# Will this change to a Trainium2 kernel pass its check?

The kernel runs 3 model parts in a row (internlm, longf, tinymoe) on the 8 cores of one Trainium2 chip. It is written with Tile and Bass and kept as a source tree under src/, which a build step joins into one file. The check builds it, runs it in the instruction-level simulator with the race detector on, and compares the outputs with a reference. The source before the change passes.

## The change

~~~diff
--- a/src/internlm/attend.py
+++ b/src/internlm/attend.py
@@ -37,7 +37,7 @@
     softmax.turned(k, u, where(k, u)[2], where(k, u)[4], k.nc.scalar)
 def mix_pe(k, u):
     i = ORDER[u // GROUP]
-    free = [(k.s.ve, i + 1), (k.s.me, u) if u else (k.s.gp, 3)]
+    free = [(k.s.ve, i + 1), *([(k.s.me, u)] if u else [])]
     softmax.mix_pe(k, u, k.bank[7][:, 0:128], [k.t.v[:, j] for j in range(i + 1)], free)
 def mixed_dve(k, u):
     i, g = ORDER[u // GROUP], u % GROUP
--- a/src/internlm/output.py
+++ b/src/internlm/output.py
@@ -2,20 +2,18 @@
 from src.internlm.config import BLOCKS, CHUNKS, FIRST, MIX0_IN, MIX_IN, OWN, UNITS, block
 def next_bank(k, b):
     return k.bank[5 + b][:, 0:128]
-def next_pe(k, j, free):
+def next_pe(k, j, b, free):
     pe, t, s = k.nc.tensor, k.t, k.s
-    k.stream.wait(pe, "xo", "wo_next", "wo_rest")
-    for b in range(2):
-        pe.wait_ge(*free[b])
-        pe.matmul(next_bank(k, b), block(t.xo[:, j], b), t.ident, start=True, stop=False, skip_group_check=True)
-    pe.wait_ge(getattr(s, f"x1t{j}"), MIX_IN)
-    for b in range(2):
-        accumulate(pe, next_bank(k, b), ((block(t.wo[:, c], b), t.mixT[:, j, c // 2, c % 2]) for c in range(CHUNKS)), new=False).then_inc(s.ob, 1)
-def next_dve(k, j, n):
-    dve, s = k.nc.vector, k.s
-    for b in range(2):
-        dve.wait_ge(s.ob, 2 * n + b + 1)
-        dve.tensor_copy(k.t.yT[:, j, b], next_bank(k, b)).then_inc(s.yb0, 1)
+    if j == b == 0:
+        k.stream.wait(pe, "xo", "wo_next", "wo_rest")
+    pe.wait_ge(*free)
+    pe.matmul(next_bank(k, b), block(t.xo[:, j], b), t.ident, start=True, stop=False, skip_group_check=True)
+    if b == 0:
+        pe.wait_ge(getattr(s, f"x1t{j}"), MIX_IN)
+    accumulate(pe, next_bank(k, b), ((block(t.wo[:, c], b), t.mixT[:, j, c // 2, c % 2]) for c in range(CHUNKS)), new=False).then_inc(s.ob, 1)
+def next_dve(k, j, b):
+    k.nc.vector.wait_ge(k.s.ob, 2 * j + b + 1)
+    k.nc.vector.tensor_copy(k.t.yT[:, j, b], next_bank(k, b)).then_inc(k.s.yb0, 1)
 def rest_block(k, b):
     return k.bank[1][:, 256 * (b - 2) : 256 * (b - 1)]
 def rest_begin_pe(k):
--- a/src/internlm/plan.py
+++ b/src/internlm/plan.py
@@ -32,10 +32,11 @@
         if h == 0:
             load("x1", rows_of_x(k, 1))
     load("wq", half(t.wq, "w_q", 0), half(t.wq, "w_q", 1))
+    load("x2", rows_of_x(k, 2))
+    by_tile = lambda n: ins["internlm_" + n].rearrange("(i p) e -> p i e", p=128)
+    load("turn", (t.cs[:, 0], by_tile("cos")), (t.cs[:, 1], by_tile("sin")))
 def load_more(k):
-    by_tile = lambda n: k.ins["internlm_" + n].rearrange("(i p) e -> p i e", p=128)
-    k.stream.load("turn", (k.t.cs[:, 0], by_tile("cos")), (k.t.cs[:, 1], by_tile("sin")))
-    for i in range(2, TILES):
+    for i in range(3, TILES):
         k.stream.load(f"x{i}", rows_of_x(k, i))
 def load_output(k):
     t, x, w = k.t, k.ins["internlm_x"], k.ins["internlm_w_o"].rearrange("(c p) n -> p c n", p=128)
--- a/src/longf/attend.py
+++ b/src/longf/attend.py
@@ -31,7 +31,7 @@
     return k.bank[7 - 4 * (u % 2)][0:64, 0:128]
 def mix_pe(k, u):
     t, h, n = where(u)
-    free = [(k.s.me, max(u - 1, FIRST_UNIT))]
+    free = [(k.s.gp, 3)] if u == FIRST_UNIT else [(k.s.me, max(u - 1, FIRST_UNIT))]
     softmax.mix_pe(k, u, mix_bank(k, u), [k.t.vv[:, j, 64 * h : 64 * h + 64] for j in range(n // 128)], free)
 def mixed_dve(k, u):
     t, h, n = where(u)
--- a/src/longf/handover.py
+++ b/src/longf/handover.py
@@ -2,16 +2,16 @@
 from src.common.routes import IDS, order, rank
 from src.internlm.config import tile_of
 from src.longf.config import HALO, LOCAL_TILE, LOCAL_TOKEN, MATES, PARTS, X_IN, X_OUT
-def block(k, arm, j, b, n):
+def block(k, arm, j, b):
     g, t, s, me = k.nc.gpsimd, k.t, k.s, rank(arm)
-    g.wait_ge(s.yb0, n + 1)
+    g.wait_ge(s.yb0, 2 * j + b + 1)
     l, m, lo = LOCAL_TILE[me // MATES][tile_of(me // MATES, j)], me % MATES, 64 * (me % 2)
     part = (t.lx[lo : lo + 64, l, 4 + m // 2], t.yT[0:64, j, b], lo) if b else (t.lx[:, l, m], t.yT[:, j, b], 0)
     send_all(g, arm, {peer: [part] for peer in order(me)[::2]}, getattr(s, f"x2r{l}{b}"), s.x2s)
-def halo(k, arm):
+def halo(k, arm, n):
     g, t, s, me = k.nc.gpsimd, k.t, k.s, rank(arm)
-    g.wait_ge(s.ld, 1)
-    g.wait_ge(s.la, 1)
+    g.wait_ge(s.ld, n)
+    g.wait_ge(s.la, n)
     inner = [(t.kk[:, 0, 256:384], t.kk[:, 0, 128:256], 0), (t.kk[0:64, 1, 256:384], t.kk[0:64, 1, 128:256], 0), (t.vv[:, 2], t.vv[:, 1], 0)]
     send_all(g, arm, {me ^ 4: inner}, s.x2h, s.x2hs)
 def own(k, arm):
--- a/src/longf/plan.py
+++ b/src/longf/plan.py
@@ -17,21 +17,21 @@
 LOCAL = "lk lq ld la xl wj lo st pr rs ct xb xf xt xv up ge dn dc dd zz yb".split()
 REMOTE = [*(f"x2r{l}{b}" for l in range(2) for b in range(2)), "x2h", *(f"x{n}{r}" for n in ("3r", "4b") for r in range(4)), "x4r", "y1r"]
 SENT = ["x2s", "x2hs", "x3s", "x4s", "x4bs", "y1s"]
-def load_heads(k):
+def heads(k):
+    loads = []
     for dst, n in ((k.t.wk2, "w_k"), (k.t.wq2, "w_q"), (k.t.wv2, "w_v")):
         rows = k.ins["longf_" + n].rearrange("(m r) n -> r m n", r=QUARTER)
-        ends = [(dst[64 * a : 64 * a + 64, 4:6], rows[128:QUARTER, a::2]) for a in range(2)]
-        k.stream.load("heads_" + n, (dst[:, 0:4], rows[0:128]), *ends)
+        parts = [(dst[:, 0:4], rows[0:128]), *((dst[64 * a : 64 * a + 64, 4:6], rows[128:QUARTER, a::2]) for a in range(2))]
+        loads += [(j, *part) for j, part in zip(k.stream.book("heads_" + n, len(parts)), parts)]
+    return loads
+def load_small(k):
+    row = lambda n, lo, hi: k.ins["longf_" + n][lo:hi].unsqueeze(0)
     parts = ((B_V, "b_v", 0, 192), (B_Q, "b_q", 0, 192), (B_K, "b_k", 0, 128), (B_3 + 64, "b_k", 128, 192))
-    k.stream.load("biases", *((k.t.rows[64:65, at : at + hi - lo], k.ins["longf_" + n][lo:hi].unsqueeze(0)) for at, n, lo, hi in parts))
-def load_small(k):
-    t, ins = k.t, k.ins
-    row = lambda n, lo, hi: ins["longf_" + n][lo:hi].unsqueeze(0)
-    half = lambda n, h: row(n, HALF * h, HALF * h + HALF).to_broadcast([64, HALF])
-    k.stream.load("bo", (t.rows[0:1, 768:1536], row("b_o", 0, 768)))
-    k.stream.load("vec", *((t.vec[64 * h : 64 * h + 64, j], half(n, h)) for j, n in enumerate(("g_a", "b_a", "g_m", "b_m")) for h in range(2)))
-    k.stream.load("bup", (t.rows[0:1, 0:768], row("b_up", 0, 768)))
-    k.stream.load("bdown", (t.rows[32:33, 0:768], row("b_down", 0, 768)))
+    k.stream.load("biases", *((k.t.rows[64:65, at : at + hi - lo], row(n, lo, hi)) for at, n, lo, hi in parts))
+    for name, n, part, at in (("bo", "b_o", 0, 768), ("bup", "b_up", 0, 0), ("bdown", "b_down", 32, 0)):
+        k.stream.load(name, (k.t.rows[part : part + 1, at : at + 768], row(n, 0, 768)))
+    both = lambda n: k.ins["longf_" + n].rearrange("(h n) -> h n", h=2).unsqueeze(1).to_broadcast([2, 64, HALF])
+    k.stream.load("vec", *((k.t.vec[:, j], both(n)) for j, n in enumerate(("g_a", "b_a", "g_m", "b_m"))))
 def load_rows(k, name, dst, source):
     src = k.ins["longf_" + source].rearrange("(c p) n -> p c n", p=128)
     k.stream.load(name, *((dst[:, c], src[:, c]) for c in range(6)), cut=SHORT)
--- a/src/longf/project.py
+++ b/src/longf/project.py
@@ -1,15 +1,14 @@
 from src.common.matmul import accumulate
 from src.common.types import ACT, ALU
 from src.longf.config import B_3, B_K, B_Q, B_V, CHUNKS, PARTS, SCALE, X_IN
-ORDER = (1, 0)
 KBANK, QBANK = (5, 2), (6, 3)
 def join_pool(k):
     g, t = k.nc.gpsimd, k.t
     k.stream.wait(g, "heads_w_q", "heads_w_k")
     for n, w in enumerate((t.wq2, t.wk2)):
         g.tensor_copy(t.w3[:, :, 64 * n : 64 * n + 64], w[:, :, 128:192]).then_inc(k.s.wj, 1)
-def pe(k, n, free):
-    pe, t, s, l = k.nc.tensor, k.t, k.s, ORDER[n]
+def pe(k, n, l, free):
+    pe, t, s = k.nc.tensor, k.t, k.s
     if n == 0:
         k.stream.wait(pe, "heads_w_k", "heads_w_q", "heads_w_v", "biases")
         pe.wait_ge(s.wj, 2)
@@ -29,15 +28,15 @@
     last.then_inc(s.lk, 1)
     accumulate(pe, qacc[:, 0:128], ((t.wq2[:, c, 0:128], x[c]) for c in range(CHUNKS)), new=False)
     accumulate(pe, qacc[:, 128:320], ((x[c], t.wv2[:, c]) for c in range(CHUNKS)), new=False).then_inc(s.lq, 1)
-def dve(k, n):
-    dve, t, l, acc = k.nc.vector, k.t, ORDER[n], k.bank[KBANK[n]]
+def dve(k, n, l):
+    dve, t, acc = k.nc.vector, k.t, k.bank[KBANK[n]]
     here = slice(128 * l, 128 * l + 128)
     dve.wait_ge(k.s.lk, n + 1)
     dve.tensor_copy(t.kk[:, 0, here], acc[:, 0:128])
     dve.tensor_copy(t.kk[0:64, 1, here], acc[64:128, 128:256])
     dve.tensor_scalar(t.q[0:64, 1, here], acc[0:64, 128:256], SCALE, None, ALU.mult).then_inc(k.s.ld, 1)
-def act(k, n):
-    a, t, l, acc = k.nc.scalar, k.t, ORDER[n], k.bank[QBANK[n]]
+def act(k, n, l):
+    a, t, acc = k.nc.scalar, k.t, k.bank[QBANK[n]]
     a.wait_ge(k.s.lq, n + 1)
     a.activation(t.q[:, 0, 128 * l : 128 * l + 128], acc[:, 0:128], ACT.Copy, scale=SCALE)
     a.copy(t.vv[:, l], acc[:, 128:320]).then_inc(k.s.la, 1)
--- a/src/order/attention.py
+++ b/src/order/attention.py
@@ -12,13 +12,16 @@
         (first if rank(arm) < MATES else second)(k)
 def sp(k):
     plan.load(k)
-    mplan.load_small(k)
+    k.here = k.nc.sync.partition_id() == 0
     plan.load_more(k)
     plan.load_output(k)
-    k.here = k.nc.sync.partition_id() == 0
-    lplan.load_heads(k)
     plan.load_rest(k)
-    mplan.load_pieces(k, 0, 2)
+    heads_left = lplan.heads(k)
+    for n in range(6):
+        mplan.load_parts(k, 0, n, n + 1)
+        for part in heads_left[3 * n // 2 : 3 * (n + 1) // 2]:
+            k.stream.start(*part)
+    mplan.load_small(k)
     lplan.load_small(k)
 def pe(k):
     warm.ones_pe(k, 8, 6)
@@ -31,12 +34,10 @@
     project.pe(k, 0, 8, 16, ("wk", "wv"))
     project.pe(k, 1, 0, 16, ("wk", "wv"))
     project.pe(k, 0, 0, 16, ("wq",))
-    gates.pe(k)
     turn.pe(k, 2)
     project.pe(k, 1, 0, 16, ("wq",))
-    project.pe(k, 2, 0, 3)
+    project.pe(k, 2, 0, 8)
     heads.pe(k, 0)
-    project.pe(k, 2, 3, 8)
     turn.pe(k, 3)
     project.pe(k, 2, 8, 9)
     heads.pe(k, 1)
@@ -55,64 +56,67 @@
     project.pe(k, 3, 9, 12)
     attend.scores_pe(k, 2)
     attend.scores_pe(k, 3)
+    project.pe(k, 3, 12, 16)
     turn.pe(k, 4)
-    project.pe(k, 3, 12, 16)
-    project.pe(k, 4, 0, 4)
     attend.turn_pe(k, 2)
-    project.pe(k, 4, 4, 6)
+    project.pe(k, 4, 0, 2)
     attend.turn_pe(k, 3)
     attend.mix_pe(k, 2)
     heads.pe(k, 3)
+    project.pe(k, 4, 2, 6)
     attend.mix_pe(k, 3)
-    project.pe(k, 4, 6, 8)
     attend.scores_pe(k, 4)
     attend.scores_pe(k, 5)
-    project.pe(k, 4, 8, 10)
+    project.pe(k, 4, 6, 11)
     attend.scores_pe(k, 6)
     attend.scores_pe(k, 7)
-    project.pe(k, 4, 10, 12)
     attend.turn_pe(k, 4)
-    project.pe(k, 4, 12, 14)
+    project.pe(k, 4, 11, 14)
     attend.turn_pe(k, 5)
     attend.mix_pe(k, 4)
     project.pe(k, 4, 14, 16)
     attend.mix_pe(k, 5)
-    attend.turn_pe(k, 6)
-    attend.turn_pe(k, 7)
-    attend.mix_pe(k, 6)
-    attend.mix_pe(k, 7)
     by_half(k, k.nc.tensor, first_pe, second_pe)
 def first_pe(k):
     s = k.s
-    output.next_pe(k, 1, [(s.ex, 6), (s.ex, 6)])
-    heads.pe(k, 4)
-    output.next_pe(k, 0, [(s.yb0, 1), (s.yb0, 2)])
-    attend.scores_pe(k, 8)
-    attend.scores_pe(k, 9)
-    attend.turn_pe(k, 8)
-    lproject.pe(k, 0, (s.yb0, 4))
-    attend.mix_pe(k, 8)
-    attend.turn_pe(k, 9)
-    attend.mix_pe(k, 9)
-    lproject.pe(k, 1, (s.ex, 10))
-def second_pe(k):
-    s = k.s
+    for b in range(2):
+        output.next_pe(k, 0, b, (s.ex, 6))
+    for u in (6, 7):
+        attend.turn_pe(k, u)
+        attend.mix_pe(k, u)
     heads.pe(k, 4)
     attend.scores_pe(k, 8)
     attend.scores_pe(k, 9)
-    output.next_pe(k, 0, [(s.ex, 6), (s.ex, 6)])
+    for b in range(2):
+        output.next_pe(k, 1, b, (s.yb0, b + 1))
     attend.turn_pe(k, 8)
+    attend.mix_pe(k, 8)
     attend.turn_pe(k, 9)
+    lproject.pe(k, 0, 0, (s.yb0, 4))
+    attend.mix_pe(k, 9)
+    lproject.pe(k, 1, 1, (s.ex, 10))
+def second_pe(k):
+    s = k.s
+    for u in (6, 7):
+        attend.turn_pe(k, u)
+        attend.mix_pe(k, u)
+    heads.pe(k, 4)
+    attend.scores_pe(k, 8)
+    attend.scores_pe(k, 9)
+    output.next_pe(k, 0, 0, (s.ex, 6))
+    attend.turn_pe(k, 8)
     attend.mix_pe(k, 8)
+    output.next_pe(k, 0, 1, (s.ex, 6))
+    attend.turn_pe(k, 9)
     attend.mix_pe(k, 9)
-    lproject.pe(k, 0, (s.yb0, 2))
-    output.next_pe(k, 1, [(s.ld, 1), (s.la, 1)])
-    lproject.pe(k, 1, (s.ex, 10))
+    lproject.pe(k, 0, 1, (s.yb0, 2))
+    output.next_pe(k, 1, 0, (s.ld, 1))
+    output.next_pe(k, 1, 1, (s.la, 1))
+    lproject.pe(k, 1, 0, (s.ex, 10))
 def act(k):
     k.nc.scalar.preload_act_table_set("natural_log_exp_and_others")
     for i in range(3):
         norm.act(k, i)
-    gates.act(k)
     project.value_act(k, 0)
     norm.act(k, 3)
     heads.act(k, 0)
@@ -147,13 +151,17 @@
     attend.exp_act(k, 9)
     attend.turned_act(k, 8)
     attend.turned_act(k, 9)
-    for n in range(2):
-        lproject.act(k, n)
+    by_half(k, k.nc.scalar, first_act, second_act)
+def first_act(k):
+    lproject.act(k, 0, 0)
+    lproject.act(k, 1, 1)
+def second_act(k):
+    lproject.act(k, 0, 1)
+    lproject.act(k, 1, 0)
 def dve(k):
     for i in range(2):
         for b in range(2):
             turn.dve(k, i, b)
-    gates.diagonal_dve(k)
     project.products_dve(k, 0)
     turn.dve(k, 2, 0)
     turn.dve(k, 2, 1)
@@ -169,10 +177,10 @@
     attend.mixed_dve(k, 1)
     attend.max_dve(k, 2)
     attend.max_dve(k, 3)
-    turn.dve(k, 4, 0)
     project.products_dve(k, 3)
     project.sums(k, 3, 1, k.nc.vector)
     attend.weigh_dve(k, 2)
+    turn.dve(k, 4, 0)
     attend.weigh_dve(k, 3)
     turn.dve(k, 4, 1)
     attend.mixed_dve(k, 2)
@@ -193,53 +201,66 @@
     attend.mixed_dve(k, 7)
     by_half(k, k.nc.vector, first_dve, second_dve)
 def first_dve(k):
+    output.next_dve(k, 0, 0)
+    output.next_dve(k, 0, 1)
+    attend.mixed_dve(k, 6)
+    attend.mixed_dve(k, 7)
+    attend.max_dve(k, 8)
+    attend.max_dve(k, 9)
     output.next_dve(k, 1, 0)
-    output.next_dve(k, 0, 1)
+    attend.weigh_dve(k, 8)
+    output.next_dve(k, 1, 1)
+    attend.weigh_dve(k, 9)
+    attend.mixed_dve(k, 8)
+    lproject.dve(k, 0, 0)
+    attend.mixed_dve(k, 9)
+    gates.diagonal_dve(k)
+    lproject.dve(k, 1, 1)
+def second_dve(k):
+    attend.mixed_dve(k, 6)
+    attend.mixed_dve(k, 7)
     attend.max_dve(k, 8)
     attend.max_dve(k, 9)
     attend.weigh_dve(k, 8)
-    attend.weigh_dve(k, 9)
-    lproject.dve(k, 0)
-    attend.mixed_dve(k, 8)
-    attend.mixed_dve(k, 9)
-    lproject.dve(k, 1)
-def second_dve(k):
-    attend.max_dve(k, 8)
-    attend.max_dve(k, 9)
     output.next_dve(k, 0, 0)
-    attend.weigh_dve(k, 8)
     attend.weigh_dve(k, 9)
     attend.mixed_dve(k, 8)
+    output.next_dve(k, 0, 1)
     attend.mixed_dve(k, 9)
-    lproject.dve(k, 0)
+    lproject.dve(k, 0, 1)
+    gates.diagonal_dve(k)
+    output.next_dve(k, 1, 0)
     output.next_dve(k, 1, 1)
-    lproject.dve(k, 1)
+    lproject.dve(k, 1, 0)
 def pool(k):
     consts.pool(k)
     for i in range(3):
         for half in range(2):
             project.sums(k, i, half, k.nc.gpsimd)
-    project.sums(k, 3, 0, k.nc.gpsimd)
-    lproject.join_pool(k)
     for arm in k.nc.gpsimd.switch_core_id(n=IDS):
-        for i in (1, 2, 3):
-            gather.tile(k, arm, i)
+        gather.tile(k, arm, 1)
+        project.sums(k, 3, 0, k.nc.gpsimd)
+        gather.tile(k, arm, 2)
+        gather.tile(k, arm, 3)
         project.sums(k, 4, 0, k.nc.gpsimd)
+        lproject.join_pool(k)
         (first_pool if rank(arm) < MATES else second_pool)(k, arm)
         handover.own(k, arm)
 def first_pool(k, arm):
-    for n, (j, b) in enumerate(((1, 0), (1, 1), (0, 0), (0, 1))):
-        handover.block(k, arm, j, b, n)
+    handover.block(k, arm, 0, 0)
+    handover.block(k, arm, 0, 1)
     gather.first(k, arm)
-    handover.halo(k, arm)
+    handover.block(k, arm, 1, 0)
+    handover.block(k, arm, 1, 1)
     gather.tile(k, arm, 4)
+    handover.halo(k, arm, 2)
 def second_pool(k, arm):
     gather.first(k, arm)
-    handover.block(k, arm, 0, 0, 0)
-    handover.block(k, arm, 0, 1, 1)
+    handover.block(k, arm, 0, 0)
+    handover.block(k, arm, 0, 1)
     gather.tile(k, arm, 4)
-    handover.halo(k, arm)
-    handover.block(k, arm, 1, 0, 2)
-    handover.block(k, arm, 1, 1, 3)
+    handover.halo(k, arm, 1)
+    handover.block(k, arm, 1, 0)
+    handover.block(k, arm, 1, 1)
 PROGRAMS = (consts.act, sp, pool, pe, act, dve)
 
--- a/src/order/longf.py
+++ b/src/order/longf.py
@@ -1,12 +1,14 @@
 from src.internlm import output as first
 from src.longf import attend, handover, plan, scatter
+from src.tinymoe import gates
 from src.tinymoe import plan as mplan
 def sp(k):
     handover.out_sp(k)
     plan.load_output(k)
     plan.load_up(k)
-    mplan.load_pieces(k, 2, 4)
+    mplan.load_pieces(k, 1, 4)
 def pe(k):
+    gates.pe(k)
     first.rest_begin_pe(k)
     for u in (10, 11, 12):
         attend.scores_pe(k, u)
@@ -34,6 +36,7 @@
     for step, u in zip("xxtxttxxtxtt", (10, 11, 10, 12, 11, 12, 13, 14, 13, 15, 14, 15)):
         (attend.exp_act if step == "x" else attend.turned_act)(k, u)
 def dve(k):
+    gates.dve(k)
     steps = {"m": attend.max_dve, "w": attend.weigh_dve, "o": attend.mixed_dve}
     for step, u in zip("mmwmwowoommwmwowoo", (10, 11, 10, 12, 11, 10, 12, 11, 12, 13, 14, 13, 15, 14, 13, 15, 14, 15)):
         steps[step](k, u)
--- a/src/tinymoe/gates.py
+++ b/src/tinymoe/gates.py
@@ -1,4 +1,5 @@
 from src.common.types import ALU
+from src.internlm.config import UNITS
 from src.tinymoe.config import EXPERTS, TOKENS
 def diagonal_dve(k):
     dve, t, gp = k.nc.vector, k.t, k.s.gp
@@ -12,9 +13,10 @@
 def pe(k):
     pe, t, s = k.nc.tensor, k.t, k.s
     pe.wait_ge(s.gp, 2)
+    pe.wait_ge(s.me, UNITS)
     pe.matmul(k.bank[7][:, 0 : EXPERTS * TOKENS], t.ones[0:TOKENS, :], t.diag.rearrange("t e u -> t (e u)"), start=True, stop=True).then_inc(s.gq, 1)
-def act(k):
-    a, t, s = k.nc.scalar, k.t, k.s
-    a.wait_ge(s.gq, 1)
-    a.copy(t.gb.rearrange("p e t -> p (e t)"), k.bank[7][:, 0 : EXPERTS * TOKENS]).then_inc(s.gp, 1)
+def dve(k):
+    dve, t, s = k.nc.vector, k.t, k.s
+    dve.wait_ge(s.gq, 1)
+    dve.tensor_copy(t.gb.rearrange("p e t -> p (e t)"), k.bank[7][:, 0 : EXPERTS * TOKENS]).then_inc(s.gp, 1)
 
~~~

## Review

The diff reorders every engine program in src/order/attention.py, moves gates.pe to src/order/longf.py and changes counts waited on. From its hunks on dve and pool, this look asks in what order the unchanged lines of the act, dve and pool programs stand, above all whether mixed_dve for units 6 and 7 already has a place before by_half.

~~~text
$ cat -n src/order/attention.py | sed -n '108,187p'
108	    lproject.pe(k, 0, (s.yb0, 2))
109	    output.next_pe(k, 1, [(s.ld, 1), (s.la, 1)])
110	    lproject.pe(k, 1, (s.ex, 10))
111	def act(k):
112	    k.nc.scalar.preload_act_table_set("natural_log_exp_and_others")
113	    for i in range(3):
114	        norm.act(k, i)
115	    gates.act(k)
116	    project.value_act(k, 0)
117	    norm.act(k, 3)
118	    heads.act(k, 0)
119	    project.value_act(k, 1)
120	    norm.half_act(k, 0)
121	    heads.act(k, 1)
122	    norm.half_act(k, 1)
123	    attend.exp_act(k, 0)
124	    attend.exp_act(k, 1)
125	    norm.last_act(k)
126	    project.value_act(k, 2)
127	    attend.turned_act(k, 0)
128	    attend.turned_act(k, 1)
129	    heads.act(k, 2)
130	    attend.exp_act(k, 2)
131	    attend.exp_act(k, 3)
132	    project.value_act(k, 3)
133	    attend.turned_act(k, 2)
134	    attend.turned_act(k, 3)
135	    heads.act(k, 3)
136	    attend.exp_act(k, 4)
137	    attend.exp_act(k, 5)
138	    attend.turned_act(k, 4)
139	    attend.exp_act(k, 6)
140	    attend.exp_act(k, 7)
141	    attend.turned_act(k, 5)
142	    attend.turned_act(k, 6)
143	    attend.turned_act(k, 7)
144	    heads.act(k, 4)
145	    project.value_act(k, 4)
146	    attend.exp_act(k, 8)
147	    attend.exp_act(k, 9)
148	    attend.turned_act(k, 8)
149	    attend.turned_act(k, 9)
150	    for n in range(2):
151	        lproject.act(k, n)
152	def dve(k):
153	    for i in range(2):
154	        for b in range(2):
155	            turn.dve(k, i, b)
156	    gates.diagonal_dve(k)
157	    project.products_dve(k, 0)
158	    turn.dve(k, 2, 0)
159	    turn.dve(k, 2, 1)
160	    project.products_dve(k, 1)
161	    turn.dve(k, 3, 0)
162	    turn.dve(k, 3, 1)
163	    attend.max_dve(k, 0)
164	    attend.max_dve(k, 1)
165	    project.products_dve(k, 2)
166	    attend.weigh_dve(k, 0)
167	    attend.weigh_dve(k, 1)
168	    attend.mixed_dve(k, 0)
169	    attend.mixed_dve(k, 1)
170	    attend.max_dve(k, 2)
171	    attend.max_dve(k, 3)
172	    turn.dve(k, 4, 0)
173	    project.products_dve(k, 3)
174	    project.sums(k, 3, 1, k.nc.vector)
175	    attend.weigh_dve(k, 2)
176	    attend.weigh_dve(k, 3)
177	    turn.dve(k, 4, 1)
178	    attend.mixed_dve(k, 2)
179	    attend.mixed_dve(k, 3)
180	    attend.max_dve(k, 4)
181	    attend.max_dve(k, 5)
182	    attend.weigh_dve(k, 4)
183	    attend.max_dve(k, 6)
184	    attend.max_dve(k, 7)
185	    attend.weigh_dve(k, 5)
186	    attend.mixed_dve(k, 4)
187	    attend.weigh_dve(k, 6)
~~~

Those lines stop at weigh_dve(6) on line 187 and did not yet show mixed_dve for units 6 and 7. The dve hunk keeps mixed_dve(k, 7) as a context line before by_half and adds mixed_dve for 6 and 7 to both halves. This look asks whether both remain in the common part, and in what order pool ran.

~~~text
$ cat -n src/order/attention.py | sed -n '186,245p'
186	    attend.mixed_dve(k, 4)
187	    attend.weigh_dve(k, 6)
188	    attend.weigh_dve(k, 7)
189	    attend.mixed_dve(k, 5)
190	    project.products_dve(k, 4)
191	    project.sums(k, 4, 1, k.nc.vector)
192	    attend.mixed_dve(k, 6)
193	    attend.mixed_dve(k, 7)
194	    by_half(k, k.nc.vector, first_dve, second_dve)
195	def first_dve(k):
196	    output.next_dve(k, 1, 0)
197	    output.next_dve(k, 0, 1)
198	    attend.max_dve(k, 8)
199	    attend.max_dve(k, 9)
200	    attend.weigh_dve(k, 8)
201	    attend.weigh_dve(k, 9)
202	    lproject.dve(k, 0)
203	    attend.mixed_dve(k, 8)
204	    attend.mixed_dve(k, 9)
205	    lproject.dve(k, 1)
206	def second_dve(k):
207	    attend.max_dve(k, 8)
208	    attend.max_dve(k, 9)
209	    output.next_dve(k, 0, 0)
210	    attend.weigh_dve(k, 8)
211	    attend.weigh_dve(k, 9)
212	    attend.mixed_dve(k, 8)
213	    attend.mixed_dve(k, 9)
214	    lproject.dve(k, 0)
215	    output.next_dve(k, 1, 1)
216	    lproject.dve(k, 1)
217	def pool(k):
218	    consts.pool(k)
219	    for i in range(3):
220	        for half in range(2):
221	            project.sums(k, i, half, k.nc.gpsimd)
222	    project.sums(k, 3, 0, k.nc.gpsimd)
223	    lproject.join_pool(k)
224	    for arm in k.nc.gpsimd.switch_core_id(n=IDS):
225	        for i in (1, 2, 3):
226	            gather.tile(k, arm, i)
227	        project.sums(k, 4, 0, k.nc.gpsimd)
228	        (first_pool if rank(arm) < MATES else second_pool)(k, arm)
229	        handover.own(k, arm)
230	def first_pool(k, arm):
231	    for n, (j, b) in enumerate(((1, 0), (1, 1), (0, 0), (0, 1))):
232	        handover.block(k, arm, j, b, n)
233	    gather.first(k, arm)
234	    handover.halo(k, arm)
235	    gather.tile(k, arm, 4)
236	def second_pool(k, arm):
237	    gather.first(k, arm)
238	    handover.block(k, arm, 0, 0, 0)
239	    handover.block(k, arm, 0, 1, 1)
240	    gather.tile(k, arm, 4)
241	    handover.halo(k, arm)
242	    handover.block(k, arm, 1, 0, 2)
243	    handover.block(k, arm, 1, 1, 3)
244	PROGRAMS = (consts.act, sp, pool, pe, act, dve)
~~~

Yes: lines 192 and 193 run mixed_dve for units 6 and 7 before by_half on line 194, and the hunk keeps line 193, so with the added lines in first_dve and second_dve both units run twice. Hazards: surplus increments of the semaphore me, second reads of bank 7. What does src/internlm/attend.py's mixed_dve wait on, write and increment?

~~~text
$ cat -n src/internlm/attend.py | sed -n '1,60p'
1	from src.common import softmax
2	from src.internlm.config import FIRST, GROUP, ORDER, TILES
3	def where(k, u):
4	    i, g = ORDER[u // GROUP], u % GROUP
5	    if i == 0:
6	        return i, g, 128, k.bank[0][:, 128 * g : 128 * g + 128], k.bank16[4]
7	    if i < TILES - 1:
8	        return i, g, 128 * (i + 1), k.bank[5 + g], k.bank16[4]
9	    two = k.every[:, 0:2] if g == 0 else k.every[:, 2:4]
10	    return i, g, 640, two.rearrange("p b n -> p (b n)"), k.bank16[1 if g else 4]
11	def both(engine, u, sem):
12	    if ORDER[u // GROUP] == 0:
13	        engine.wait_ge(sem, (u | 1) + 1)
14	def scores_pe(k, u):
15	    i, g, n, s, _ = where(k, u)
16	    free = [] if g else [(k.s.ke, i + 1)]
17	    if i == 0:
18	        free += [(k.s.xe, 2 * TILES)]
19	    elif i < TILES - 1:
20	        free += [(k.s.ex, u - 1)] if u >= GROUP else []
21	    else:
22	        free += [(k.s.ve, TILES)] if g else [(k.s.ex, u)]
23	    q, keys = k.t.qkT[:, g, 128 * i : 128 * i + 128], k.t.qkT[:, 2]
24	    softmax.scores_pe(k, u, s, [(q, keys[:, lo : min(lo + 512, n)], lo) for lo in range(0, n, 512)], [(k.t.causal, n - 128)], free)
25	def max_dve(k, u):
26	    both(k.nc.vector, u, k.s.sc)
27	    softmax.max_dve(k, u, where(k, u)[3], where(k, u)[2])
28	def exp_act(k, u):
29	    both(k.nc.scalar, u, k.s.mx)
30	    softmax.exp_act(k, u, where(k, u)[3], where(k, u)[2])
31	def weigh_dve(k, u):
32	    softmax.weigh_dve(k, u, where(k, u)[2])
33	def turn_pe(k, u):
34	    free = [(k.s.ex, 9)] if u == 9 else [(k.s.te, u), (k.s.ke, 2 if u < GROUP else 3)]
35	    softmax.turn_pe(k, u, where(k, u)[2], where(k, u)[4], free)
36	def turned_act(k, u):
37	    softmax.turned(k, u, where(k, u)[2], where(k, u)[4], k.nc.scalar)
38	def mix_pe(k, u):
39	    i = ORDER[u // GROUP]
40	    free = [(k.s.ve, i + 1), (k.s.me, u) if u else (k.s.gp, 3)]
41	    softmax.mix_pe(k, u, k.bank[7][:, 0:128], [k.t.v[:, j] for j in range(i + 1)], free)
42	def mixed_dve(k, u):
43	    i, g = ORDER[u // GROUP], u % GROUP
44	    mix, mine = k.bank[7][:, 0:128], k.t.mine[:, i]
45	    if i == 0:
46	        softmax.mixed(k, u, mix.rearrange("e (d t) -> e d t", t=FIRST), mine.rearrange("e (d h t) -> e h d t", h=GROUP, t=FIRST)[:, g], k.nc.vector)
47	    else:
48	        softmax.mixed(k, u, mix, mine[:, 128 * g : 128 * g + 128], k.nc.vector)
~~~

The diff's mix_pe hunk calls softmax.mix_pe with a free list; its import gives the module's place. Which waits does src/common/softmax.py place before the mix matmuls overwrite the bank, and what do the weighing, turning and mixing steps wait on and increment?

~~~text
$ cat -n src/common/softmax.py | sed -n '1,60p'
1	from src.common.matmul import accumulate
2	from src.common.types import ACT, ALU, X
3	SECOND = 10
4	def ring(k, name, u, n):
5	    return getattr(k.t, name if u < SECOND else name + "2")[:, u % 2, 0:n]
6	def scores_pe(k, u, s, parts, masks, free):
7	    pe = k.nc.tensor
8	    for sem, value in free:
9	        pe.wait_ge(sem, value)
10	    todo = [(a, b, lo, True) for a, b, lo in parts] + [(k.t.ident, m, lo, False) for m, lo in masks]
11	    for n, (a, b, lo, new) in enumerate(todo):
12	        last = pe.matmul(s[:, lo : lo + b.shape[-1]], a, b, start=new, stop=n == len(todo) - 1, skip_group_check=True)
13	    last.then_inc(k.s.sc, 1)
14	def max_dve(k, u, s, n):
15	    k.nc.vector.wait_ge(k.s.sc, u + 1)
16	    k.nc.vector.tensor_reduce(k.t.stat[:, u, 0:1], s[:, 0:n], X, ALU.max, negate=True).then_inc(k.s.mx, 1)
17	def exp_act(k, u, s, n):
18	    act = k.nc.scalar
19	    if u >= 2:
20	        act.wait_ge(k.s.nm, u - 1)
21	    act.wait_ge(k.s.mx, u + 1)
22	    act.activation(ring(k, "p", u, n), s[:, 0:n], ACT.Exp, bias=k.t.stat[:, u, 0:1], accum_out=k.t.stat[:, u, 1:2]).then_inc(k.s.ex, 1)
23	def weigh_dve(k, u, n):
24	    dve = k.nc.vector
25	    dve.wait_ge(k.s.ex, u + 1)
26	    dve.reciprocal(k.t.stat[:, u, 2:3], k.t.stat[:, u, 1:2]).then_inc(k.s.rc, 1)
27	    if u >= 2:
28	        dve.wait_ge(k.s.pt, u - 1)
29	    dve.wait_ge(k.s.rc, u + 1)
30	    dve.tensor_scalar(ring(k, "pn", u, n), ring(k, "p", u, n), k.t.stat[:, u, 2:3], None, ALU.mult).then_inc(k.s.nm, 1)
31	def turn_pe(k, u, n, bank, free):
32	    pe = k.nc.tensor
33	    for sem, value in free:
34	        pe.wait_ge(sem, value)
35	    pe.wait_ge(k.s.nm, u + 1)
36	    for lo in range(0, n, 128):
37	        last = pe.transpose(bank[:, lo : lo + 128], ring(k, "pn", u, n)[:, lo : lo + 128], k.t.ident)
38	    last.then_inc(k.s.pt, 1)
39	def turned(k, u, n, bank, engine):
40	    if u >= 2:
41	        engine.wait_ge(k.s.pv, u - 1)
42	    engine.wait_ge(k.s.pt, u + 1)
43	    copy = engine.tensor_copy if engine is k.nc.vector else engine.copy
44	    copy(ring(k, "pT", u, n), bank[:, 0:n]).then_inc(k.s.te, 1)
45	def mix_pe(k, u, mix, values, free):
46	    pe = k.nc.tensor
47	    for sem, value in free:
48	        pe.wait_ge(sem, value)
49	    pe.wait_ge(k.s.te, u + 1)
50	    weights = ring(k, "pT", u, 128 * len(values))
51	    accumulate(pe, mix, ((v, weights[:, 128 * j : 128 * j + 128]) for j, v in enumerate(values))).then_inc(k.s.pv, 1)
52	def mixed(k, u, mix, dst, engine):
53	    engine.wait_ge(k.s.pv, u + 1)
54	    copy = engine.tensor_copy if engine is k.nc.vector else engine.copy
55	    copy(dst, mix).then_inc(k.s.me, 1)
~~~

Each mixed_dve waits pv for its unit, copies bank 7 into mine and adds one to me; mix_pe(9) waits me 9 and te 10. Two surplus copies take me to 10 before unit 8 is mixed. Who else waits on or increments the semaphore me anywhere, and does anything clear it?

~~~text
$ grep -rnE '\bs\.me\b|\.mine\b|"me"|\bORDER\b' src
src/internlm/config.py:7:ORDER = (1, 2, 3, 0, 4)
src/internlm/attend.py:2:from src.internlm.config import FIRST, GROUP, ORDER, TILES
src/internlm/attend.py:4:    i, g = ORDER[u // GROUP], u % GROUP
src/internlm/attend.py:12:    if ORDER[u // GROUP] == 0:
src/internlm/attend.py:39:    i = ORDER[u // GROUP]
src/internlm/attend.py:40:    free = [(k.s.ve, i + 1), (k.s.me, u) if u else (k.s.gp, 3)]
src/internlm/attend.py:43:    i, g = ORDER[u // GROUP], u % GROUP
src/internlm/attend.py:44:    mix, mine = k.bank[7][:, 0:128], k.t.mine[:, i]
src/internlm/gather.py:3:from src.internlm.config import FIRST, GROUP, MATES, MIX0_OUT, ORDER, OWN
src/internlm/gather.py:5:    k.nc.gpsimd.wait_ge(k.s.me, GROUP * (ORDER.index(i) + 1))
src/internlm/gather.py:11:    send_all(g, arm, {peer: [(to, t.mine[:, i], 0)] for peer in order(me) if peer // MATES == die}, getattr(s, f"x1t{j}"), s.x1s)
src/internlm/gather.py:15:    to, mine = t.mixT0[:, me].rearrange("e h t -> e (h t)"), t.mine[:, 0].rearrange("e (d n) -> e d n", n=GROUP * FIRST)
src/common/softmax.py:55:    copy(dst, mix).then_inc(k.s.me, 1)
src/longf/mlp.py:30:        pe.wait_ge(s.me, FIRST_UNIT + UNITS)
src/longf/project.py:4:ORDER = (1, 0)
src/longf/project.py:12:    pe, t, s, l = k.nc.tensor, k.t, k.s, ORDER[n]
src/longf/project.py:33:    dve, t, l, acc = k.nc.vector, k.t, ORDER[n], k.bank[KBANK[n]]
src/longf/project.py:40:    a, t, l, acc = k.nc.scalar, k.t, ORDER[n], k.bank[QBANK[n]]
src/longf/attend.py:34:    free = [(k.s.me, max(u - 1, FIRST_UNIT))]
src/longf/scatter.py:7:        g.wait_ge(s.me, FIRST_UNIT + UNITS)
src/longf/scatter.py:14:    k.nc.sync.wait_ge(k.s.me, FIRST_UNIT + UNITS)
~~~

Those lines also showed the old mix_pe(0) waiting gp 3, a count the diff moves to another phase with gates, while longf's mix_pe now waits it at FIRST_UNIT. Which lines increment and which wait on gp, and on gq, over the whole of src?

~~~text
$ grep -rnE 's\.gp\b|s\.gq\b|\bgp\b.*(wait|inc)|(wait_ge|then_inc)\(gp' src
src/tinymoe/gates.py:4:    dve, t, gp = k.nc.vector, k.t, k.s.gp
src/tinymoe/gates.py:7:    dve.tensor_copy(t.gtf, t.gt).then_inc(gp, 1)
src/tinymoe/gates.py:8:    dve.wait_ge(gp, 1)
src/tinymoe/gates.py:11:    last.then_inc(gp, 1)
src/tinymoe/gates.py:14:    pe.wait_ge(s.gp, 2)
src/tinymoe/gates.py:15:    pe.matmul(k.bank[7][:, 0 : EXPERTS * TOKENS], t.ones[0:TOKENS, :], t.diag.rearrange("t e u -> t (e u)"), start=True, stop=True).then_inc(s.gq, 1)
src/tinymoe/gates.py:18:    a.wait_ge(s.gq, 1)
src/tinymoe/gates.py:19:    a.copy(t.gb.rearrange("p e t -> p (e t)"), k.bank[7][:, 0 : EXPERTS * TOKENS]).then_inc(s.gp, 1)
src/internlm/attend.py:40:    free = [(k.s.ve, i + 1), (k.s.me, u) if u else (k.s.gp, 3)]
~~~

gp rises in gates.py lines 7, 11 and 19; me rises on softmax.py line 55 and the listed lines show no clear of it. ORDER gives units 6 and 7 tile 0 and units 8 and 9 tile 4. gather.py line 5 waits on me, and lines 11 and 15 read mine: at which count does each send start, relative to the second copies?

~~~text
$ cat -n src/internlm/gather.py | sed -n '1,45p'
1	from src.common.exchange import send_all
2	from src.common.routes import NEAR, order, rank
3	from src.internlm.config import FIRST, GROUP, MATES, MIX0_OUT, ORDER, OWN
4	def done(k, i):
5	    k.nc.gpsimd.wait_ge(k.s.me, GROUP * (ORDER.index(i) + 1))
6	def tile(k, arm, i):
7	    g, t, s, me = k.nc.gpsimd, k.t, k.s, rank(arm)
8	    done(k, i)
9	    die, j = divmod(i - 1, OWN)
10	    to = t.mixT[:, j, me].rearrange("e h t -> e (h t)")
11	    send_all(g, arm, {peer: [(to, t.mine[:, i], 0)] for peer in order(me) if peer // MATES == die}, getattr(s, f"x1t{j}"), s.x1s)
12	def first(k, arm):
13	    g, t, s, me = k.nc.gpsimd, k.t, k.s, rank(arm)
14	    done(k, 0)
15	    to, mine = t.mixT0[:, me].rearrange("e h t -> e (h t)"), t.mine[:, 0].rearrange("e (d n) -> e d n", n=GROUP * FIRST)
16	    send_all(g, arm, {peer: [(to, mine[:, peer // MATES], 0)] for peer in order(me)}, s.x1r0, s.x1s0, NEAR, 8)
17	def sent_first(k, engine):
18	    engine.wait_ge(k.s.x1s0, MIX0_OUT)
~~~

The same grep put MIX_IN's companions and ORDER in src/internlm/config.py, and the diff makes output.next_pe for j 0 precede the mixes of units 6 and 7 on PE in the first half. Which tile stands behind j on each half, so could that wait block on a gather that needs later mixes?

~~~text
$ cat -n src/internlm/config.py | sed -n '1,40p'
1	TOKENS, WIDTH, HEAD = 640, 2048, 128
2	TILES = 5
3	CHUNKS = 16
4	GROUP = 2
5	SCALE = 0.088388348
6	UNITS = TILES * GROUP
7	ORDER = (1, 2, 3, 0, 4)
8	MATES, OWN = 4, 2
9	FIRST = 64
10	RANGES = ((0, 192), (768, 320))
11	BLOCKS = 4
12	MIX0_IN, MIX_IN = 8 * 2, 4 * 4 + 4 * 2
13	MIX0_OUT, MIX_OUT = 8 * 2, OWN * 4 * 4 + OWN * 4 * 2
14	def block(ap, b):
15	    return ap[:, 128 * b : 128 * b + 128]
16	def tile_of(die, j):
17	    return 1 + OWN * die + j
18	def columns_of(rank):
19	    (a, n), (b, m) = RANGES
20	    return [(a + n * (rank % MATES), 0, n), (b + m * (rank % MATES), n, m)]
~~~

gather.tile starts at me 2, 4, 6 and 10 for tiles 1 to 4, gather.first at me 8; j names tiles 1 and 2 on die 0, so next_pe there needs no later mix. The surplus copies thus reach 10 before units 8 and 9. Next, the build risk: do book, called in the hunk on src/longf/plan.py, and load_parts and start, called in the sp hunk of src/order/attention.py, exist and with which arguments?

~~~text
$ grep -rnE 'def (load_parts|load_pieces|book|start|load|wait|by_half|first|second|ones_pe)\b|vec=|\bvec\b.*=' src
src/tinymoe/plan.py:39:def load_parts(k, j, lo, hi):
src/tinymoe/plan.py:47:def load_pieces(k, lo, hi):
src/internlm/plan.py:22:def load(k):
src/internlm/gather.py:12:def first(k, arm):
src/common/warm.py:1:def ones_pe(k, count, bank):
src/common/stream.py:7:    def book(self, name, count):
src/common/stream.py:12:    def start(self, n, dst, src, cut=None):
src/common/stream.py:20:    def load(self, name, *parts, cut=None):
src/common/stream.py:23:    def wait(self, engine, *names):
src/order/attention.py:10:def by_half(k, engine, first, second):
src/build.py:158:def load(name):
~~~

Yes, load_parts(k, j, lo, hi), book(name, count) and start(n, dst, src, cut) exist, matching the hunks' calls in arity; the stream has its own counting in src/common/stream.py. From that result: does booking the heads before other loads keep each wait tied to its own transfers, or can later starts meet or block an earlier name's count?

~~~text
$ cat -n src/common/stream.py | sed -n '1,40p'
1	from math import prod
2	RING, SHORT, BIG = 16, 1024, 2**15
3	class Stream:
4	    def __init__(self, nc, tc):
5	        self.nc, self.ring = nc, [tc.alloc_semaphore(f"ring{n}") for n in range(RING)]
6	        self.numbers, self.next, self.window, self.big = {}, 0, RING, []
7	    def book(self, name, count):
8	        assert name not in self.numbers, name
9	        self.numbers[name] = range(self.next, self.next + count)
10	        self.next += count
11	        return self.numbers[name]
12	    def start(self, n, dst, src, cut=None):
13	        if n >= RING:
14	            self.there(self.nc.sync, n - RING)
15	        if prod(dst.shape) >= BIG:
16	            if self.window < RING and len(self.big) >= self.window:
17	                self.there(self.nc.sync, self.big[-self.window])
18	            self.big += [n] if n not in self.big else []
19	        self.nc.sync.dma_start(dst, src, max_dma_last_dim=cut).then_inc(self.ring[n % RING], 16)
20	    def load(self, name, *parts, cut=None):
21	        for n, (dst, src) in zip(self.book(name, len(parts)), parts):
22	            self.start(n, dst, src, cut)
23	    def wait(self, engine, *names):
24	        for name in names:
25	            for part in range(len(self.numbers[name])):
26	                self.wait_part(engine, name, part)
27	    def wait_part(self, engine, name, part):
28	        self.there(engine, self.numbers[name][part])
29	    def there(self, engine, n):
30	        engine.wait_ge(self.ring[n % RING], 16 * (n // RING + 1))
~~~

A start of number n waits on ring number n - 16, so a piece booked after the nine heads parts could wait on a heads part not yet started on the same queue; stream.py alone leaves that open. How many numbers does each load_parts call in src/tinymoe/plan.py book, and could one reach a heads number too early?

~~~text
$ cat -n src/tinymoe/plan.py | sed -n '28,62p'
28	def load_small(k):
29	    k.stream.load("gates", (k.t.gt, k.ins["tinymoe_gates"][:]))
30	    k.stream.load("gm", (k.t.gm, k.ins["tinymoe_g_m"].rearrange("(p c) -> p c", c=CHUNKS)))
31	def parts_of(k, j):
32	    kind, e = PIECES[j]
33	    dst, src = getattr(k.t, f"piece{j}"), k.ins["tinymoe_w_" + kind][e]
34	    if kind == "down":
35	        src, step = src.rearrange("(f p) n -> p f n", p=128), 1
36	    else:
37	        src, step = src.rearrange("(p c) n -> p c n", c=CHUNKS), 2 if j < EARLY else 4
38	    return [(dst[:, c : c + step], src[:, c : c + step]) for c in range(0, dst.shape[1], step)]
39	def load_parts(k, j, lo, hi):
40	    name, parts = f"piece{j}", parts_of(k, j)
41	    if lo == 0:
42	        for sem, value in room(k, j):
43	            k.nc.sync.wait_ge(sem, value)
44	        k.stream.book(name, len(parts))
45	    for n, part in list(zip(k.stream.numbers[name], parts))[lo:hi]:
46	        k.stream.start(n, *part, SHORT if j < EARLY else None)
47	def load_pieces(k, lo, hi):
48	    for j in range(lo, hi):
49	        load_parts(k, j, 0, CHUNKS)
~~~

piece0 starts at number h + 9 + n for n up to 5, so it waits at most on h + 14 - 16 = h - 2, before the first heads number h: no block there, for up to six parts; the count of parts was not shown. Last question: how do the libraries tell a race on memory from one on a semaphore?

~~~text
$ grep -rnE '([Rr]ace.{0,60}[Ss]emaphore|[Ss]emaphore.{0,60}[Rr]ace\b|[Rr]ace condition|race_detect|uninitialized read)' lib/concourse
(library or docs, not printed)
~~~

Those lines showed SemaphoreRace as a subclass of RaceCondition in race_detector.pyi, but not the rule that separates them. The me increments named by mixed_dve in attention.py stand in one program order on one engine, while the copies and sends touch the same bytes of mine, so the memory race is likely first. Does the check report a data race?

## Verdict

1. The change adds mixed_dve for units 6 and 7 to first_dve and second_dve, but keeps src/order/attention.py:192-193, so both units are copied twice.
2. Before, each unit was copied once. softmax.py:53-55 waits pv, copies bank 7 into mine and adds one to me, so me counted finished units.
3. Now me reaches 8 after lines 192-193. gather.first (gather.py:14-16) may then read mine[:, 0] while the second copies of units 6 and 7 write it (attend.py:44-46). pv 7 and pv 8 are already met and no wait on the send precedes those copies. The second copy of unit 6 also carries unit 7's mix. This weighs most: data race, likely soonest on the second half, where gather.first comes first on pool.
4. The surplus takes me to 10 before units 8 and 9. gather.tile(4), at me 10 (gather.py:5, config.py:7), can read mine[:, 4] before it is written. mix_pe(9), at me 9, can overwrite bank 7 before mixed_dve(8) reads it.
5. Closed: next_pe j 0 on die 0 needs tile 1 (config.py:17), sent at me 2. stream.py:13-14 makes piece0 part n up to 5 wait below the heads numbers.
6. Open: piece0's part count, the vec transfer's shape, gates' bank 7 use in the next phase, moved projections' banks, and the detector's rule for semaphore races.

Forecast: data race.

## The check

~~~text
tile_stack_internlm_longf_tinymoe.py: 44 modules, 1789 lines
E   concourse.bass_interp.WorkerRaceCondition: Worker process crashed during simulation: 5 (exit code 1), 6 (exit code 1), 7 (exit code 1), 8 (exit code 1)
E   Worker 5 raised bass_rust.RaceCondition: Single-core race (core 4)
E   WRITE(timed_kernel/mine_121) without proper synchronization with prior op READ(timed_kernel/mine_121) that updates x1s0 to 16, but this WRITE only waited on x1s0 >= 0. The prior op reads the source of core 4's remote-DMA group 3 and is complete once directions 0 to 48 of the group's 128 have arrived (directions are numbered from 0, transfer by transfer: first the read_sems of a transfer's sources on other cores, then the write_sems of its destinations; a group in which some transfer has neither has one more direction, which never arrives): 16 of them arrived; core 4 semaphore 117: arrival value 1, this WRITE is ordered after 0; core 4 semaphore 117: arrival value 1, this WRITE is ordered after 0; core 4 semaphore 117: arrival value 1, this WRITE is ordered after 0; core 4 semaphore 117: arrival value 1, this WRITE is ordered after 0; core 4 semaphore 117: arrival value 1, this WRITE is ordered after 0; core 4 semaphore 117: arrival value 1, this WRITE is ordered after 0; core 4 semaphore 117: arrival value 1, this WRITE is ordered after 0; core 4 semaphore 117: arrival value 1, t
E   Prior Instruction I-4658 :  PL RemoteDMAHostgenTriggerAnt wait:S[me]>=8 out=[dt.bfloat16@timed_kernel/mixT0_135_set+33280:[[1024, 8], [1, 128]], dt.bfloat16@timed_kernel/mixT0_135_set+41472:[[1024, 8], [1, 128]], dt.bfloat16@timed_kernel/mixT0_135_set+49664:[[1024, 8], [1, 128]], dt.bfloat16@timed_kernel/mixT0_135_set+57856:[[1024, 8], [1, 128]], dt.bfloat16@timed_kernel/mixT0_135_set+512:[[1024, 8], [1, 128]], dt.bfloat16@timed_kernel/mixT0_135_set+8704:[[1024, 8], [1, 128]], dt.bfloat16@timed_kernel/mixT0_135_set+16896:[[1024, 8], [1, 128]], dt.bfloat16@timed_kernel/mixT0_135_set+25088:[[1024, 8], [1, 128]], dt.bfloat16@timed_kernel/mixT0_135_set+98816:[[1024, 8], [1, 128]], dt.bfloat16@timed_kernel/mixT0_135_set+107008:[[1024, 8], [1, 128]], dt.bfloat16@timed_kernel/mixT0_135_set+115200:[[1024, 8], [1, 128]], dt.bfloat16@timed_kernel/mixT0_135_set+123392:[[1024, 8], [1, 128]], dt.bfloat16@timed_kernel/mixT0_135_set+66048:[[1024, 8], [1, 128]], dt.bfloat16@timed_kernel/mixT0_135_set+74240:[[1024, 8], [1, 128]], dt.bfloat16@timed_kernel/mixT0_135_set+82432:[[1024, 8], [1, 128]],
E   (The other workers' errors are in this exception's `raised`, and on stderr.)
1 failed
~~~

## Finding the cause

Yes: a data race was reported, core 4, a write of mine against the send that waits me 8, without a wait on x1s0; the reading matches the second copies after gather.first. From the changed dve hunk: where do the duplicated mixed_dve lines now stand in src/order/attention.py, and what surrounds them?

~~~text
$ cat -n src/order/attention.py | sed -n '190,245p'
190	    attend.weigh_dve(k, 4)
191	    attend.max_dve(k, 6)
192	    attend.max_dve(k, 7)
193	    attend.weigh_dve(k, 5)
194	    attend.mixed_dve(k, 4)
195	    attend.weigh_dve(k, 6)
196	    attend.weigh_dve(k, 7)
197	    attend.mixed_dve(k, 5)
198	    project.products_dve(k, 4)
199	    project.sums(k, 4, 1, k.nc.vector)
200	    attend.mixed_dve(k, 6)
201	    attend.mixed_dve(k, 7)
202	    by_half(k, k.nc.vector, first_dve, second_dve)
203	def first_dve(k):
204	    output.next_dve(k, 0, 0)
205	    output.next_dve(k, 0, 1)
206	    attend.mixed_dve(k, 6)
207	    attend.mixed_dve(k, 7)
208	    attend.max_dve(k, 8)
209	    attend.max_dve(k, 9)
210	    output.next_dve(k, 1, 0)
211	    attend.weigh_dve(k, 8)
212	    output.next_dve(k, 1, 1)
213	    attend.weigh_dve(k, 9)
214	    attend.mixed_dve(k, 8)
215	    lproject.dve(k, 0, 0)
216	    attend.mixed_dve(k, 9)
217	    gates.diagonal_dve(k)
218	    lproject.dve(k, 1, 1)
219	def second_dve(k):
220	    attend.mixed_dve(k, 6)
221	    attend.mixed_dve(k, 7)
222	    attend.max_dve(k, 8)
223	    attend.max_dve(k, 9)
224	    attend.weigh_dve(k, 8)
225	    output.next_dve(k, 0, 0)
226	    attend.weigh_dve(k, 9)
227	    attend.mixed_dve(k, 8)
228	    output.next_dve(k, 0, 1)
229	    attend.mixed_dve(k, 9)
230	    lproject.dve(k, 0, 1)
231	    gates.diagonal_dve(k)
232	    output.next_dve(k, 1, 0)
233	    output.next_dve(k, 1, 1)
234	    lproject.dve(k, 1, 0)
235	def pool(k):
236	    consts.pool(k)
237	    for i in range(3):
238	        for half in range(2):
239	            project.sums(k, i, half, k.nc.gpsimd)
240	    for arm in k.nc.gpsimd.switch_core_id(n=IDS):
241	        gather.tile(k, arm, 1)
242	        project.sums(k, 3, 0, k.nc.gpsimd)
243	        gather.tile(k, arm, 2)
244	        gather.tile(k, arm, 3)
245	        project.sums(k, 4, 0, k.nc.gpsimd)
~~~

The lines stand at src/order/attention.py:200-201, before by_half on line 202, and again at 206-207 in first_dve and 220-221 in second_dve. Removing the common pair leaves one copy per unit and keeps the new order by half. Does the check pass with lines 200 and 201 gone?

The message names a WRITE of mine on core 4 that waited on x1s0 >= 0, against the earlier remote-DMA READ of mine issued by Pool at me >= 8, which is gather.first (src/internlm/gather.py:12-16). The DVE program runs mixed_dve for units 6 and 7 at src/order/attention.py:200-201, which brings me to 8 and releases that send. It then enters second_dve, whose lines 220-221 run both units again: src/common/softmax.py:53-55 finds pv already at its counts and copies bank 7 into mine[:, 0] while the send still reads it. The change added lines 206-207 and 220-221 and left the old pair in place, so me also rises to 10 before units 8 and 9 are copied.

~~~diff
--- a/src/order/attention.py
+++ b/src/order/attention.py
@@ -197,8 +197,6 @@
     attend.mixed_dve(k, 5)
     project.products_dve(k, 4)
     project.sums(k, 4, 1, k.nc.vector)
-    attend.mixed_dve(k, 6)
-    attend.mixed_dve(k, 7)
     by_half(k, k.nc.vector, first_dve, second_dve)
 def first_dve(k):
     output.next_dve(k, 0, 0)
~~~

The check will likely pass: each unit is then copied once, me reaches 8 after unit 7 on both halves, and no later copy on DVE writes mine[:, 0] after gather.first is released. The open points of the review could still bring another failure.

~~~text
tile_stack_internlm_longf_tinymoe.py: 44 modules, 1787 lines
Relative error of output 0 in the simulator: 3.439e-03
Relative error of output 1 in the simulator: 5.690e-03
Relative error of output 2 in the simulator: 6.907e-03
1 passed
~~~

## Why

The change added mixed_dve for units 6 and 7 to first_dve and second_dve in src/order/attention.py but kept the same two calls before by_half, so the DVE program copied both units twice. Each of these copies moves bank 7 into mine[:, 0] and adds one to me (src/common/softmax.py:53-55). The first pair brought me to 8, the count gather.first awaits before sending mine[:, 0]; the second pair did not wait on x1s0. The check reported a RaceCondition on core 4: a write of mine against the read issued at me >= 8. Removing the common pair alone made the check pass. The effects of the surplus counts on gather.tile(4) and mix_pe(9) were not isolated. In these versions, copying units 6 and 7 once each, the second copy bringing me to 8, held; copying them again after that failed.

Read before the verdict: src/order/attention.py:108-187, src/order/attention.py:186-245, src/internlm/attend.py:1-60, src/common/softmax.py:1-60, src/internlm/gather.py:1-45, src/internlm/config.py:1-40, src/common/stream.py:1-40, src/tinymoe/plan.py:28-62.
